# Will this change to a Trainium2 kernel pass its check?

The kernel runs 3 model parts in a row (persimmon, moonl, qwen317) on the 8 cores of one Trainium2 chip. It is written with Tile and Bass and kept as a source tree under src/, which a build step joins into one file. The check builds it, runs it in the instruction-level simulator with the race detector on, and compares the outputs with a reference. The source before the change passes.

## The change

~~~diff
--- a/src/common/exchange.py
+++ b/src/common/exchange.py
@@ -36,27 +36,35 @@
         for lo, hi, tile in chunks:
             last = ex.gather(tile[:], own[:, lo * n : hi * n])
     return chunks, last
-def to_rank0(ctx, stream, slot, mine, whole, behind=None, then=lambda: None):
+def to_rank0(ctx, stream, pieces, whole, behind=None, then=lambda: None):
     tc = ctx.tc
     with tc.collective(replica_groups=GROUP, shared_outs=[whole], sems=1, stream=stream) as cc:
         (got,) = cc.sems
         for arm in tc.SwitchCoreId([mybir.EngineType.Pool], n=128):
-            rank = arm.logical % CORES
+            rank, sent = arm.logical % CORES, []
             if rank:
                 peer = get_cc_xor_peer_info(arm.logical, rank)
-                send = cc.remote_dma(slot(rank), mine, remote_sem=got, pid=peer.peer_pid, routing_id=peer.peer_routing_id,
-                                     dma_engine_mask=peer.peer_dma_mask)
+                for slot, mine in pieces:
+                    sent.append(cc.remote_dma(slot(rank), mine, remote_sem=got, pid=peer.peer_pid, routing_id=peer.peer_routing_id,
+                                              dma_engine_mask=peer.peer_dma_mask))
             else:
                 total = sum(bin(get_cc_xor_peer_info(arm.logical + r, r).peer_dma_mask).count("1") for r in range(1, CORES))
                 cc.wait_entry_barrier(synchronizes=[whole])
-                send = ctx.nc.gpsimd.dma_start(out=slot(0), in_=mine)
-                cc.wait_inc(got, total, acquire=[whole])
+                for slot, mine in pieces:
+                    sent.append(ctx.nc.gpsimd.dma_start(out=slot(0), in_=mine))
+                cc.wait_inc(got, total * len(pieces), acquire=[whole])
                 then()
-            if behind is not None:
+            for send in sent if behind is not None else ():
                 order.after(ctx, send, behind, "others have the DMA engines")
-def publish(ctx, n, mine, tiles, behind):
-    whole = ctx.nc.dram_tensor(f"whole_{n}", [tiles, CORES, OWN, mine.shape[-1]], BF)
+def publish(ctx, name, n, y, blocks, behind=None):
+    count = sum(hi - lo for lo, hi in blocks)
+    whole, at, pieces, stores = ctx.nc.dram_tensor(f"whole_{name}", [count, CORES, OWN, y.shape[-1]], BF), 0, [], []
+    for lo, hi in blocks:
+        part = whole[at : at + hi - lo]
+        one = hi - lo == 1
+        pieces.append((lambda rank, part=part, one=one: part[0, rank] if one else part[:, rank], y[OWN * lo : OWN * hi, :]))
+        stores.append((ctx.outs[n][128 * lo : 128 * hi, :], part.rearrange("i r j f -> (i r j) f")))
+        at += hi - lo
     flat = whole[:, :, :, :].rearrange("i r j f -> (i r j) f")
-    to_rank0(ctx, f"publish_{n}", lambda rank: whole[:, rank, :, :], mine, flat, behind,
-             lambda: ctx.nc.gpsimd.dma_start(out=ctx.outs[n][:, :], in_=flat))
+    to_rank0(ctx, f"publish_{name}", pieces, flat, behind, lambda: [ctx.nc.gpsimd.dma_start(out=out, in_=in_) for out, in_ in stores])
 
--- a/src/common/places.py
+++ b/src/common/places.py
@@ -40,7 +40,7 @@
     "m_mixT": (2, A + 30), "m_one": (1 / 32, *(A + 55 + i / 32 for i in range(16))), "m_sq": (1, A + 38),
     "m_x3": (6, A + 32), "m_n3": (3, A + 39), "m_h3": (2, A + 42), "m_h3_all": (7.5, W + 88.5, W + 91, W + 96),
     "m_hid": (5, A + 44), "m_th": (1.25, A + 10, A + 11.25), "m_gate": (1.25, A + 12.5, A + 13.75),
-    "m_part": (3, A + 55, A + 58), "m_arrived": (3, A, A + 3, A + 6, A + 16, A + 19), "m_y1": (3, W + 116),
+    "m_part": (3, A + 55, A + 58, W + 103.5, W + 88.5), "m_arrived": (3, A, A + 3, A + 6, A + 16, A + 19), "m_y1": (3, W + 116),
 }
 QWEN = {
     "k_past": (4, A + 10, W + 106.5, W + 84, W + 110.5), "v_past": (16, W),
--- a/src/moonl/down.py
+++ b/src/moonl/down.py
@@ -1,12 +1,17 @@
 from src.common.arena import Banks
 from src.common.exchange import Exchange
 from src.common.pipeline import Pipeline
-from src.common.types import ALU, BF, ENGINES, F32, OWN, P
+from src.common.types import ALU, BF, F32, OWN, P
 from src.moonl import config as c
-ORDER = (4, 0, 1, 2, 3)
-def tile(ctx, plan, i, pipe, ring):
-    nc, part, banks = ctx.nc, ctx.tile("m_part", [P, c.WIDTH], BF), [ring.next([P, 512], F32) for _ in range(c.WIDTH // 512)]
-    with pipe.section() as s:
+FIRST = c.TILES - 1
+def begin(ctx, plan):
+    plan.arrived = {i: ctx.tile("m_arrived", [P, c.WIDTH], BF) for i in range(c.TILES)}
+    plan.y, plan.parts = ctx.tile("m_y1", [c.MY_TOKENS, c.WIDTH], BF), {}
+    plan.pipe, plan.ring, plan.sums = Pipeline(ctx, "m_down"), Banks(ctx, "m_down", (0, 1, 2)), Banks(ctx, "m_sum", [6])
+def tile(ctx, plan, i):
+    nc, part = ctx.nc, ctx.tile("m_part", [P, c.WIDTH], BF)
+    banks = [plan.ring.next([P, 512], F32) for _ in range(c.WIDTH // 512)]
+    with plan.pipe.section() as s:
         for a, y in enumerate(banks):
             cols = slice(512 * a, 512 * a + 512)
             for k in range(c.HT):
@@ -17,35 +22,18 @@
             s.add(engine, nc.scalar.mul(part[:, cols], y[:], 0.5) if engine == "act" else nc.vector.tensor_scalar_mul(part[:, cols], y[:], 0.5))
         s.finish([plan.hid, plan.w_down], "full")
         s.finish([part, *banks], "act", "dve")
-    return part
-def collect(ctx, plan, tiles, ring, chunks=range(c.WIDTH // 512), done=None):
-    n = c.MY_TOKENS
-    lo, hi = OWN * min(tiles), OWN * (max(tiles) + 1)
-    for a in (512 * k for k in chunks):
-        y = ring.next([n, 512], F32)
+    plan.parts[i] = part
+def send(ctx, plan, stream, tiles):
+    with Exchange(ctx, [plan.arrived[i][:] for i in tiles], stream) as ex:
+        for i in tiles:
+            ex.scatter(plan.arrived[i][:], plan.parts[i][:], "R (S j) f -> S (R j) f", j=OWN)
+def collect(ctx, plan, tiles, done=lambda a: None):
+    n, lo, hi = c.MY_TOKENS, 32 * (OWN * min(tiles) // 32), OWN * (max(tiles) + 1)
+    for a in range(0, c.WIDTH, 512):
+        y = plan.sums.next([n, 512], F32)
         for t, i in enumerate(tiles):
             ctx.nc.tensor.matmul(y[:], ctx.const.pick_i[:, i, :n], plan.arrived[i][:, a : a + 512], start=t == 0,
                                  stop=t == len(tiles) - 1)
         ctx.nc.vector.tensor_tensor(plan.y[lo:hi, a : a + 512], y[lo:hi, :], plan.x3[lo:hi, a : a + 512], ALU.add)
-        if done:
-            done(a // 512)
-def run(ctx, plan, squares, normed, send):
-    plan.arrived = {i: ctx.tile("m_arrived", [P, c.WIDTH], BF) for i in ORDER}
-    plan.y = ctx.tile("m_y1", [c.MY_TOKENS, c.WIDTH], BF)
-    pipe, ring, sums = Pipeline(ctx, "m_down"), Banks(ctx, "m_down", range(6)), Banks(ctx, "m_sum", [6])
-    def scatter(ex, i, part):
-        ex.scatter(plan.arrived[i][:], part[:], "R (S j) f -> S (R j) f", j=OWN)
-    first, *rest = ORDER
-    with ctx.tc.manual_schedule(engines=ENGINES):
-        with Exchange(ctx, [plan.arrived[first][:]], "m_first") as ex:
-            scatter(ex, first, tile(ctx, plan, first, pipe, ring))
-        parts = [tile(ctx, plan, rest[0], pipe, ring)]
-        collect(ctx, plan, [first], sums, done=squares)
-        normed()
-        parts.append(tile(ctx, plan, rest[1], pipe, ring))
-        send()
-        with Exchange(ctx, [plan.arrived[i][:] for i in rest], "m_down") as ex:
-            for n, i in enumerate(rest):
-                scatter(ex, i, parts[n] if n < 2 else tile(ctx, plan, i, pipe, ring))
-    return [lambda k=k: collect(ctx, plan, rest, sums, (k,)) for k in range(c.WIDTH // 512)]
+        done(a // 512)
 
--- a/src/qwen317/out.py
+++ b/src/qwen317/out.py
@@ -17,7 +17,7 @@
                              start=False, stop=d == 1)
     part = ctx.tile("q_part", [P, 512], BF)
     nc.scalar.copy(part[:], ps[:])
-    exchange.to_rank0(ctx, "out", lambda r: plan.parts[:, r, :], part[:], plan.parts[:])
+    exchange.to_rank0(ctx, "out", [(lambda r: plan.parts[:, r, :], part[:])], plan.parts[:])
 def store(ctx, plan):
     nc = ctx.nc
     y = Banks(ctx, "q_y2", [0]).next([P, 512], F32)
--- a/src/schedule.py
+++ b/src/schedule.py
@@ -2,7 +2,6 @@
 from src.common.arena import Banks
 from src.common.types import ENGINES
 from src.moonl import attention as m_attention
-from src.moonl import config as m
 from src.moonl import down as m_down
 from src.moonl import latent
 from src.moonl import loads as m_loads
@@ -79,35 +78,42 @@
     ctx.stream.hold(plan.hg_arrived)
     q_loads.values(ctx, after)
     m_up.run(ctx, plan)
-    exchange.publish(ctx, 0, plan.y0[:], p.TILES, plan.hg_arrived)
+    exchange.publish(ctx, "0", 0, plan.y0, [(0, p.TILES)], plan.hg_arrived)
     ctx.stage()
+    return lambda: [q_loads.turn_keys(ctx, after, quarter, keys[quarter], Banks(ctx, "kT", [5, 7])) for quarter in (2, 3)]
+def moonl_ends_and_qwen(ctx, before, plan, turn_keys):
     ctx.const.log_and_exp(ctx)
-    def normed():
-        take.normed(ctx, after, plan.y)
-        for quarter in (2, 3):
-            q_loads.turn_keys(ctx, after, quarter, keys[quarter], Banks(ctx, "kT", [7]))
-    sums = m_down.run(ctx, plan, lambda a: take.squares(ctx, after, plan.y, a), normed, lambda: take.send(ctx, after))
-    ctx.stage()
-    return sums
-def qwen(ctx, before, plan, sums):
+    m_down.begin(ctx, before)
     with ctx.tc.manual_schedule(engines=ENGINES):
+        m_down.tile(ctx, before, m_down.FIRST)
+        m_down.send(ctx, before, "m_first", (m_down.FIRST,))
+        m_down.tile(ctx, before, 0)
+        m_down.collect(ctx, before, (m_down.FIRST,), lambda a: take.squares(ctx, plan, before.y, a))
+        take.normed(ctx, plan, before.y)
+        m_down.tile(ctx, before, 1)
+        take.send(ctx, plan)
+        m_down.send(ctx, before, "m_down", (0, 1))
+        turn_keys()
         out.begin(ctx, plan, before.y)
         take.copies(ctx, plan)
         ps = q_heads.project(ctx, plan)
-        sums[0]()
+        m_down.tile(ctx, before, 2)
         q_heads.norm_and_turn(ctx, plan, ps)
-        sums[1]()
         s = q_attention.scores(ctx, plan)
-        sums[2]()
+        m_down.tile(ctx, before, 3)
+        m_down.send(ctx, before, "m_down_2", (2, 3))
+        m_down.collect(ctx, before, (0, 1))
         q_attention.softmax(ctx, plan, s)
         q_attention.mix(ctx, plan)
         out.send(ctx, plan)
-        warm.pe(ctx, 14, plan.w_o[:, 0, :512])
+        warm.pe(ctx, 6, plan.w_o[:, 0, :512])
+        m_down.collect(ctx, before, (2, 3))
         out.store(ctx, plan)
-    exchange.publish(ctx, 1, before.y[:], m.TILES, plan.arrived)
+    exchange.publish(ctx, "1_a", 1, before.y, [(0, 2), (4, 5)])
+    exchange.publish(ctx, "1_b", 1, before.y, [(2, 4)])
 def run(ctx):
     first, second = Persimmon(), Moonl()
     finish, third = persimmon(ctx, first, second)
-    sums = moonl(ctx, second, third, finish)
-    qwen(ctx, second, third, sums)
+    turn_keys = moonl(ctx, second, third, finish)
+    moonl_ends_and_qwen(ctx, second, third, turn_keys)
 
~~~

## Review

The diff adds two places, W + 103.5 and W + 88.5, to m_part in src/common/places.py, and keeps m_down tiles alive into the qwen phase. Which other tiles are placed over those offsets, and where do m_hid, m_arrived and the qwen tiles lie?

~~~text
$ cat -n src/common/places.py | sed -n '1,75p'
1	SBUF_KB = 207.5
2	W, A = 16.5, 145.0
3	def _const(byte, size):
4	    return (size / 1024, byte / 1024)
5	CONST = {
6	    "ident": _const(0, 256), "mask": _const(256, 256), "ones": _const(512, 256), "pick": _const(768, 32),
7	    "vec": _const(800, 480), "eps": (32 / 1024, 1280 / 1024, 1312 / 1024), "own16": _const(1344, 32), "own": _const(1376, 192),
8	    "source": _const(9248, 64), "vec_rows": _const(1632, 256), "vec_raw": _const(1888, 256), "pick_i": _const(2848, 1152),
9	    "stats": (160 / 1024, *((2144 + 160 * i) / 1024 for i in range(4))),
10	    "rows": _const(4000, 4096),
11	    "x_own": _const(8096, 4096),
12	    "q_raw": _const(8096, 1024), "own_row": _const(9120, 64), "head": _const(9184, 32), "head_block": _const(9216, 32),
13	    "table": _const(12192, 3072), "swing": _const(15264, 1536),
14	    "m_turn_k": _const(12192, 512), "m_turn_q": _const(12704, 512), "m_cs": _const(13216, 256),
15	    "q_table": _const(13472, 2048), "of_batch": _const(15520, 1024),
16	}
17	PERSIMMON = {
18	    "w_qkv_in": (24, W + 24), "w_qkv": (24, W),
19	    "w_o": (16, *(W + 24 + 16 * a for a in range(4))),
20	    "w_up": (16, *(W + 88.5 + 16 * m for m in range(2))),
21	    "w_down": (8, W, W + 8, W + 16, W + 120.5),
22	    "h": (24, A), "b_qkv": (1.5, A + 59.5), "bias": (1.5, W + 124.5), "moments": (1 / 32, A + 56.5), "first_moments": (1 / 32, A + 56.625, A + 56.6875), "all_moments": (1 / 4, A + 56.75), "x_mine": (4, A + 47), "b_col": (1, A + 57),
23	    "x": (4, *(W + 88.5 + 4 * i for i in range(6))), "n1": (4, *(W + 112.5 + 4 * i for i in range(3))),
24	    "qT": (6, A + 24), "kT": (3, A + 30), "v": (3, A + 33), "sq": (2, A + 36), "qn": (2, A + 38, A + 40), "turned": (1, A + 42, A + 43),
25	    "tmp": (2, A + 44), "p": (1.5, A + 47, A + 48.5, A + 50), "pT": (1.5, A + 51.5, A + 53, A + 54.5),
26	    "one": (1 / 32, *(A + 56 + i / 32 for i in range(16))), "mix_out": (3, A + 56.5), "mix_in": (3, A + 59.5),
27	    "cs": (0.5, A + 46), "gains": (0.5, A + 46.5),
28	    "x1": (8, A + 24), "n2": (4, A + 32), "h2": (3, A + 36), "h2_all": (9, A, A + 3, A + 9, A + 15),
29	    "hid": (12, A + 39), "relu": (1.5, A + 51, A + 52.5, A + 54), "y0": (4, A + 51),
30	    "part": (6, A + 56, A + 32), "arrived": (6, *(A + 6 * a for a in range(4))),
31	}
32	MOONL = {
33	    "m_w_q": (54, W + 24), "m_w_kv": (10.5, W + 78),
34	    "m_w_lift": (18, W + 88.5), "m_w_kT": (9, W + 106.5),
35	    "m_w_o": (12, W, W + 12, A + 39),
36	    "m_w_gu": (24, W + 24), "m_w_down": (12, W + 48),
37	    "m_n1": (3, W + 115.5), "m_h": (2, W + 118.5), "m_lat_own": (1, W + 120.5), "m_lat": (5, A), "m_latT": (5, A + 5),
38	    "m_qT": (2, A + 10), "m_rot": (1.5, A + 12), "m_t1": (3, A + 13.5), "m_t2": (3, W + 121.5), "m_rotT": (1, W + 124.5),
39	    "m_qL": (5.75, A + 32), "m_p": (1.25, A + 56, A + 57.25, A + 58.5), "m_pT": (2, A + 18, A + 20), "m_mixL": (5.75, A + 24),
40	    "m_mixT": (2, A + 30), "m_one": (1 / 32, *(A + 55 + i / 32 for i in range(16))), "m_sq": (1, A + 38),
41	    "m_x3": (6, A + 32), "m_n3": (3, A + 39), "m_h3": (2, A + 42), "m_h3_all": (7.5, W + 88.5, W + 91, W + 96),
42	    "m_hid": (5, A + 44), "m_th": (1.25, A + 10, A + 11.25), "m_gate": (1.25, A + 12.5, A + 13.75),
43	    "m_part": (3, A + 55, A + 58), "m_arrived": (3, A, A + 3, A + 6, A + 16, A + 19), "m_y1": (3, W + 116),
44	}
45	QWEN = {
46	    "k_past": (4, A + 10, W + 106.5, W + 84, W + 110.5), "v_past": (16, W),
47	    "q_kT": (8, W + 16, A + 24), "q_w_qkv": (16, W + 60), "q_w_o": (8, W + 76),
48	    "q_sums": (1 / 32, A + 61), "q_sq": (1, A + 22.5), "q_n": (4, W + 119), "q_hT_own": (0.5, W + 123), "q_hT": (4, W + 24),
49	    "q_h": (4, W + 31), "q_part": (1, W + 35), "q_arrived": (8, W + 36), "q_y2": (1, W + 44), "q_one": (0.125, W + 45),
50	    "q_qk": (1, W + 45.125), "q_u": (1, W + 46.125), "q_t": (1, W + 47.125), "q_sq2": (1, W + 48.125), "q_qkv": (0.75, W + 49.125),
51	    "q_qm": (1, W + 50), "q_p": (1, W + 51), "q_pT": (1, W + 52), "q_dot": (0.5, W + 53), "q_fresh": (0.0625, W + 53.5),
52	    "q_mix": (0.125, W + 53.625),
53	}
54	PLACES = CONST | PERSIMMON | MOONL | QWEN
~~~

The places show m_w_down at W+48 to W+60, and q_sq2, q_qkv, q_qm, q_p, q_pT, q_dot, q_fresh and q_mix starting between W+48.125 and W+53.625; q_kT has A+24. The diff now puts m_down.tile 2 and 3 among qwen steps, so m_w_down overlap is one hazard, the m_part places and semaphores others. Where are these qwen tiles, w_down, hid and the shared tiles made and used?

~~~text
$ grep -rnE '"(q_sq2|q_qkv|q_qm|q_p|q_pT|q_dot|q_fresh|q_mix|q_qk|q_u|q_t|m_w_down|m_hid|m_part|k_past|m_h3_all|m_n3|m_x3|m_h3|q_kT|q_n|m_y1)"|w_down|plan\.hid' src
src/qwen317/attention.py:9:    qm = ctx.tile("q_qm", [P, c.BATCH, c.PAIR], BF)
src/qwen317/attention.py:16:    dot = ctx.tile("q_dot", [c.ROWS, c.HEAD], F32)
src/qwen317/attention.py:22:    plan.p, plan.fresh = ctx.tile("q_p", [c.ROWS, c.PAST], BF), ctx.tile("q_fresh", [c.ROWS, c.PAIR], BF)
src/qwen317/attention.py:33:    ps, pT = Banks(ctx, "q_pT", [7]).next([P, c.ST, c.ROWS], BF), ctx.tile("q_pT", [P, c.ST, c.ROWS], BF)
src/qwen317/attention.py:37:    out = Banks(ctx, "q_mix", [5]).next([P, 2, c.BATCH], F32)
src/qwen317/attention.py:44:    plan.mix = ctx.tile("q_mix", [P, 3 * c.BATCH], BF)
src/qwen317/loads.py:19:    k_past = ctx.tile("k_past", [P, 4, c.ST, c.HEAD], BF)
src/qwen317/loads.py:24:        plan.kT = [ctx.tile("q_kT", [P, 8, c.PAST], BF) for _ in range(2)]
src/qwen317/take.py:16:    n = plan.n = ctx.tile("q_n", [P, c.WIDTH], BF)
src/qwen317/heads.py:6:    ps = Banks(ctx, "q_qkv", [4]).next([c.ROWS, 4, c.HEAD], F32)
src/qwen317/heads.py:13:    qk, u, t, sq = (ctx.tile(name, [c.ROWS, 2, c.HEAD], F32) for name in ("q_qk", "q_u", "q_t", "q_sq2"))
src/qwen317/heads.py:14:    plan.qkv = ctx.tile("q_qkv", [c.ROWS, 3, c.HEAD], BF)
src/moonl/down.py:8:    nc, part, banks = ctx.nc, ctx.tile("m_part", [P, c.WIDTH], BF), [ring.next([P, 512], F32) for _ in range(c.WIDTH // 512)]
src/moonl/down.py:13:                last = nc.tensor.matmul(y[:], plan.hid[:, k, i].rearrange("p r j -> p (r j)"), plan.w_down[:, k, cols],
src/moonl/down.py:18:        s.finish([plan.hid, plan.w_down], "full")
src/moonl/down.py:34:    plan.y = ctx.tile("m_y1", [c.MY_TOKENS, c.WIDTH], BF)
src/moonl/config.py:15:SHARDS = {"moonl_w_gate": (None, EIGHT), "moonl_w_up": (None, EIGHT), "moonl_w_down": (EIGHT, None)}
src/moonl/up.py:8:    plan.hid = ctx.tile("m_hid", [P, c.HT, c.TILES, CORES, OWN], BF)
src/moonl/up.py:33:        s.finish([plan.hid, *banks, *ths, *gates], "dve")
src/moonl/up.py:43:    out = plan.hid[:, m, :, 4 * half : 4 * half + 4, :].rearrange("p i r j -> p r i j")
src/moonl/loads.py:21:    plan.w_down = ctx.tile("m_w_down", [P, c.HT, c.WIDTH], BF)
src/moonl/loads.py:24:    ctx.stream.rows(plan.w_down, ctx.ins["moonl_w_down"], order="(k p) c -> p k c")
src/moonl/oproj.py:10:    ring = Banks(ctx, "m_x3", [4, 5, 6])
src/moonl/oproj.py:30:    rows, plan.x3 = ctx.tile("m_n3", [n, c.WIDTH], BF), ctx.tile("m_x3", [n, c.WIDTH], F32)
src/moonl/oproj.py:35:    own = ctx.tile("m_h3", [P, c.KT * n], BF)
src/moonl/oproj.py:37:    plan.hg, plan.hg_arrived = gather_chunks(ctx, "m_norm", "m_h3_all", own, n, CHUNKS)
src/common/places.py:21:    "w_down": (8, W, W + 8, W + 16, W + 120.5),
src/common/places.py:36:    "m_w_gu": (24, W + 24), "m_w_down": (12, W + 48),
src/common/places.py:41:    "m_x3": (6, A + 32), "m_n3": (3, A + 39), "m_h3": (2, A + 42), "m_h3_all": (7.5, W + 88.5, W + 91, W + 96),
src/common/places.py:42:    "m_hid": (5, A + 44), "m_th": (1.25, A + 10, A + 11.25), "m_gate": (1.25, A + 12.5, A + 13.75),
src/common/places.py:43:    "m_part": (3, A + 55, A + 58), "m_arrived": (3, A, A + 3, A + 6, A + 16, A + 19), "m_y1": (3, W + 116),
src/common/places.py:46:    "k_past": (4, A + 10, W + 106.5, W + 84, W + 110.5), "v_past": (16, W),
src/common/places.py:47:    "q_kT": (8, W + 16, A + 24), "q_w_qkv": (16, W + 60), "q_w_o": (8, W + 76),
src/common/places.py:48:    "q_sums": (1 / 32, A + 61), "q_sq": (1, A + 22.5), "q_n": (4, W + 119), "q_hT_own": (0.5, W + 123), "q_hT": (4, W + 24),
src/common/places.py:50:    "q_qk": (1, W + 45.125), "q_u": (1, W + 46.125), "q_t": (1, W + 47.125), "q_sq2": (1, W + 48.125), "q_qkv": (0.75, W + 49.125),
src/common/places.py:51:    "q_qm": (1, W + 50), "q_p": (1, W + 51), "q_pT": (1, W + 52), "q_dot": (0.5, W + 53), "q_fresh": (0.0625, W + 53.5),
src/common/places.py:52:    "q_mix": (0.125, W + 53.625),
src/persimmon/down.py:13:                last = nc.tensor.matmul(y[:], plan.hid[:, k, i].rearrange("p r j -> p (r j)"), plan.w_down[a][:, k, :],
src/persimmon/down.py:18:        s.finish([plan.hid, plan.w_down[a]], "full")
src/persimmon/config.py:18:    "persimmon_w_up": (None, EIGHT), "persimmon_b_up": (EIGHT,), "persimmon_w_down": (EIGHT, None),
(44 lines in all)
~~~

The places alone do not show what an overlap does to the order of instructions. Which files hold the arena, the tile call, stage and the release rules that decide whether a qwen tile waits for m_w_down?

~~~text
$ grep -rnE 'def |^class ' src/common
src/common/turn.py:3:def blocks(ctx, ps, rows, first, count, apart=None):
src/common/turn.py:10:def with_gain(ctx, ring, rows, put, gain, bias=None, step=4):
src/common/warm.py:4:def pe(ctx, count, values):
src/common/ctx.py:4:class Ctx:
src/common/ctx.py:5:    def __init__(self, tc, ins, outs):
src/common/ctx.py:10:    def tile(self, name, shape, dtype):
src/common/ctx.py:12:    def stage(self):
src/common/ctx.py:14:    def turn(self):
src/common/arena.py:6:class Arena:
src/common/arena.py:7:    def __init__(self, tc):
src/common/arena.py:11:    def _tag(self, name):
src/common/arena.py:14:    def tile(self, name, shape, dtype):
src/common/arena.py:22:    def bank(self, name, shape, dtype, bank):
src/common/arena.py:24:    def close(self):
src/common/arena.py:26:class Banks:
src/common/arena.py:27:    def __init__(self, ctx, name, banks):
src/common/arena.py:29:    def next(self, shape, dtype):
src/common/stream.py:5:class Stream:
src/common/stream.py:6:    def __init__(self, ctx):
src/common/stream.py:9:    def hold(self, wait):
src/common/stream.py:11:    def load(self, tile, *pieces):
src/common/stream.py:19:    def rows(self, tile, weight, step=None, order="(p k) c -> p k c", view=None):
src/common/stream.py:24:def small(ctx, out, in_, queue="scalar"):
src/common/order.py:4:def behind(ctx, later, earlier, reason):
src/common/order.py:6:def after(ctx, later, earlier, reason):
src/common/evac.py:2:def copy(ctx, out, in_, scale=None, on=None):
src/common/evac.py:14:def affine(ctx, out, in_, scale, bias, on=None):
src/common/consts.py:8:class Consts:
src/common/consts.py:9:    def __init__(self, ctx):
src/common/consts.py:21:    def _load(self, ctx, vectors, queue):
src/common/consts.py:26:    def log_and_exp(self, ctx):
src/common/consts.py:28:    def first(self, ctx):
src/common/consts.py:38:    def rest(self, ctx, behind):
src/common/consts.py:52:    def blocks(self, ctx):
src/common/consts.py:63:    def col(self, name, k):
src/common/consts.py:66:    def raw_cols(self, name, count):
src/common/consts.py:69:    def cols(self, name, count):
src/common/places.py:3:def _const(byte, size):
src/common/exchange.py:5:class Exchange:
src/common/exchange.py:6:    def __init__(self, ctx, outs, stream):
(64 lines in all)
~~~

The grep shows heads.py:13-14 making q_sq2 and q_qkv, attention.py making q_qm, q_dot and q_p, loads.py:21 making w_down as one tile and down.py:13-18 reading it. The grep of src/common lists class Arena at arena.py:6. Does the arena make a tile wait for the tiles beneath it, or check bytes some other way?

~~~text
$ cat -n src/common/arena.py | sed -n '1,50p'
1	from contextlib import ExitStack
2	from src.common.places import PLACES, SBUF_KB
3	KB = 1024
4	BANK = 2 * KB
5	SIZE = {"bfloat16": 2, "float32": 4}
6	class Arena:
7	    def __init__(self, tc):
8	        self.stack, self.count, self.turns = ExitStack(), 0, {}
9	        self.sb = self.stack.enter_context(tc.sbuf_pool(name="arena", bufs=1))
10	        self.ps = self.stack.enter_context(tc.psum_pool(name="banks", bufs=1))
11	    def _tag(self, name):
12	        self.count += 1
13	        return f"{name}_{self.count}"
14	    def tile(self, name, shape, dtype):
15	        size, *slots = PLACES[name]
16	        turn = self.turns[name] = self.turns.get(name, -1) + 1
17	        offset, need = int(slots[turn % len(slots)] * KB), SIZE[dtype.name]
18	        for n in shape[1:]:
19	            need *= n
20	        assert need <= size * KB and offset + need <= SBUF_KB * KB and offset % 32 == 0, (name, need, size, offset)
21	        return self.sb.tile(shape, dtype, name=name, tag=self._tag(name), offset=offset)
22	    def bank(self, name, shape, dtype, bank):
23	        return self.ps.tile(shape, dtype, name=name, tag=self._tag(name), offset=bank * BANK)
24	    def close(self):
25	        self.stack.close()
26	class Banks:
27	    def __init__(self, ctx, name, banks):
28	        self.mem, self.name, self.banks, self.turn = ctx.mem, name, list(banks), 0
29	    def next(self, shape, dtype):
30	        bank = self.banks[self.turn % len(self.banks)]
31	        self.turn += 1
32	        return self.mem.bank(self.name, shape, dtype, bank)
~~~

With q_sq2 and q_qkv (heads.py:13-14) placed by places.py:50 at W+48.125 to W+49.875, inside m_w_down at W+48 to W+60, the order of the writes matters. Which instructions write q_sq2 and q_qkv, and do they lie in norm_and_turn, which the diff puts before m_down.tile 3?

~~~text
$ cat -n src/qwen317/heads.py | sed -n '1,60p'
1	from src.common import norms
2	from src.common.arena import Banks
3	from src.common.types import ACT, ALU, BF, F32
4	from src.qwen317 import config as c
5	def project(ctx, plan):
6	    ps = Banks(ctx, "q_qkv", [4]).next([c.ROWS, 4, c.HEAD], F32)
7	    for k in range(c.KT):
8	        ctx.nc.tensor.matmul(ps[:], plan.h[:, k, :], plan.w_qkv[:, k, :], start=k == 0, stop=k == c.KT - 1)
9	    return ps
10	def norm_and_turn(ctx, plan, ps):
11	    nc = ctx.nc
12	    one = plan.one = ctx.tile("q_one", [c.ROWS, 32], F32)
13	    qk, u, t, sq = (ctx.tile(name, [c.ROWS, 2, c.HEAD], F32) for name in ("q_qk", "q_u", "q_t", "q_sq2"))
14	    plan.qkv = ctx.tile("q_qkv", [c.ROWS, 3, c.HEAD], BF)
15	    nc.vector.tensor_scalar_mul(u[:, 0, :], ps[:, 1, :], plan.head[:, 1:2])
16	    nc.vector.scalar_tensor_tensor(qk[:, 0, :], ps[:, 0, :], plan.head[:, 0:1], u[:, 0, :], ALU.mult, ALU.add)
17	    nc.scalar.copy(qk[:, 1, :], ps[:, 2, :])
18	    for n in range(2):
19	        nc.scalar.activation(sq[:, n, :], qk[:, n, :], ACT.Square, accum_out=one[:, n : n + 1])
20	    norms.inverse_root(ctx, one[:, 2:4], one[:, 0:2], c.EPS, 1.0 / c.HEAD)
21	    nc.scalar.copy(plan.qkv[:, 2, :], ps[:, 3, :])
22	    nc.vector.tensor_tensor(u[:], qk[:], plan.table[:, :, 0, :], ALU.mult)
23	    for lo, other in ((0, 64), (64, 0)):
24	        nc.vector.tensor_tensor(t[:, :, lo : lo + 64], qk[:, :, other : other + 64], plan.table[:, :, 1, lo : lo + 64], ALU.mult)
25	    nc.vector.tensor_tensor(u[:], u[:], t[:], ALU.add)
26	    for n in range(2):
27	        nc.vector.tensor_scalar_mul(plan.qkv[:, n, :], u[:, n, :], one[:, 2 + n : 3 + n])
~~~

The earlier grep put q_qm at attention.py:9, q_dot at 16 and q_p at 22, with places W+50, W+53 and W+51 inside m_w_down. Which of them are written in scores, which the diff also puts before m_down.tile 3?

~~~text
$ cat -n src/qwen317/attention.py | sed -n '1,50p'
1	from src.common import evac
2	from src.common.arena import Banks
3	from src.common.types import ACT, ALU, AX, BF, F32, P
4	from src.qwen317 import config as c
5	def scores(ctx, plan):
6	    nc, one = ctx.nc, plan.one
7	    ps = Banks(ctx, "q_qT", [5]).next([P, c.ROWS], BF)
8	    nc.tensor.transpose(ps[:], plan.qkv[:, 0, :], ctx.const.ident[:])
9	    qm = ctx.tile("q_qm", [P, c.BATCH, c.PAIR], BF)
10	    nc.vector.tensor_tensor(qm[:], ps[:, : c.PAIR].unsqueeze(1).broadcast_to([P, c.BATCH, c.PAIR]), plan.of_batch[:], ALU.mult)
11	    s = Banks(ctx, "q_s", [1]).next([c.ROWS, c.PAST], F32)
12	    for b in range(c.BATCH):
13	        g = b % c.GROUPS
14	        nc.tensor.matmul(s[32 * g : 32 * g + 32, :], qm[:, b, :], plan.kT[b // 8][:, b % 8, :], start=b < c.GROUPS,
15	                         stop=b >= c.BATCH - c.GROUPS)
16	    dot = ctx.tile("q_dot", [c.ROWS, c.HEAD], F32)
17	    nc.vector.tensor_tensor(dot[:], plan.qkv[:, 0, :], plan.qkv[:, 1, :], ALU.mult)
18	    nc.vector.reduce_sum(one[:, 12:13], dot[:], axis=AX.X)
19	    return s
20	def softmax(ctx, plan, s):
21	    nc, one = ctx.nc, plan.one
22	    plan.p, plan.fresh = ctx.tile("q_p", [c.ROWS, c.PAST], BF), ctx.tile("q_fresh", [c.ROWS, c.PAIR], BF)
23	    nc.vector.reduce_max(one[:, 13:14], s[:], axis=AX.X)
24	    nc.vector.tensor_scalar(one[:, 14:15], one[:, 13:14], one[:, 12:13], -1.0, ALU.max, ALU.mult)
25	    nc.scalar.activation(plan.p[:], s[:], ACT.Exp, bias=one[:, 14:15], scale=1.0, accum_out=one[:, 15:16])
26	    nc.scalar.activation(one[:, 16:17], one[:, 12:13], ACT.Exp, bias=one[:, 14:15], scale=1.0)
27	    nc.vector.tensor_tensor(one[:, 17:18], one[:, 15:16], one[:, 16:17], ALU.add)
28	    nc.vector.reciprocal(one[:, 18:19], one[:, 17:18])
29	    nc.vector.tensor_scalar_mul(plan.p[:], plan.p[:], one[:, 18:19])
30	    nc.vector.tensor_scalar(plan.fresh[:], plan.own_row[:], one[:, 16:17], one[:, 18:19], ALU.mult, ALU.mult)
31	def mix(ctx, plan):
32	    nc = ctx.nc
33	    ps, pT = Banks(ctx, "q_pT", [7]).next([P, c.ST, c.ROWS], BF), ctx.tile("q_pT", [P, c.ST, c.ROWS], BF)
34	    for k in range(c.ST):
35	        nc.tensor.transpose(ps[:, k, :], plan.p[:, 128 * k : 128 * k + 128], ctx.const.ident[:])
36	    evac.copy(ctx, pT[:], ps[:])
37	    out = Banks(ctx, "q_mix", [5]).next([P, 2, c.BATCH], F32)
38	    nc.tensor.matmul(out[:].rearrange("p d b -> p (d b)"), plan.qkv[:, 2, :], plan.fresh[:], start=True, stop=False)
39	    by_head = pT[:].rearrange("p k (g d b) -> p k g d b", g=c.GROUPS, d=2)
40	    for b in range(c.BATCH):
41	        for k in range(c.ST):
42	            nc.tensor.matmul(out[:, :, b], plan.v_past[:, b, k, :], by_head[:, k, b % c.GROUPS, :, b], start=False,
43	                             stop=b == c.BATCH - 1 and k == c.ST - 1)
44	    plan.mix = ctx.tile("q_mix", [P, 3 * c.BATCH], BF)
45	    nc.gpsimd.memset(plan.mix[:, c.PAIR :], 0.0)
46	    evac.copy(ctx, plan.mix[:, : c.PAIR], out[:].rearrange("p d b -> p (d b)"))
~~~

The grep showed w_down made at loads.py:21 and loaded at 24, from config and places of 12 KB. How is it loaded, and does any line release it or split it so that a part could be freed before tile 3?

~~~text
$ cat -n src/moonl/loads.py | sed -n '1,40p'
1	import concourse.bass as bass
2	from src.common import evac
3	from src.common.arena import Banks
4	from src.common.stream import small
5	from src.common.types import BF, F32, OWN, P
6	from src.moonl import config as c
7	def q(ctx, plan):
8	    plan.w_kv = ctx.tile("m_w_kv", [P, c.KT, c.LAT + c.ROT], BF)
9	    plan.w_q = ctx.tile("m_w_q", [P, c.KT, c.HEADS, c.HEAD_Q], BF)
10	    ctx.stream.rows(plan.w_kv, ctx.ins["moonl_w_kv"])
11	    ctx.stream.rows(plan.w_q, ctx.ins["moonl_w_q"], 4, view=plan.w_q.rearrange("p k h e -> p k (h e)"))
12	def lift(ctx, plan):
13	    plan.w_lift = ctx.tile("m_w_lift", [P, c.LT, c.HEADS, 256], BF)
14	    ctx.stream.rows(plan.w_lift, ctx.ins["moonl_w_lift"], order="(k p) c -> p k c", view=plan.w_lift.rearrange("p k h e -> p k (h e)"))
15	def o(ctx, plan, a):
16	    tile = ctx.tile("m_w_o", [P, c.KT, 512], BF)
17	    ctx.stream.rows(tile, ctx.ins["moonl_w_o"][:, 512 * a : 512 * a + 512], order="(k p) c -> p k c")
18	    plan.w_o.append(tile)
19	def mlp(ctx, plan):
20	    plan.w_gu = ctx.tile("m_w_gu", [P, 2, c.KT, c.MY_HIDDEN], BF)
21	    plan.w_down = ctx.tile("m_w_down", [P, c.HT, c.WIDTH], BF)
22	    ctx.stream.load(plan.w_gu, *((plan.w_gu[:, n], ctx.ins[f"moonl_w_{name}"].rearrange("(p k) c -> p k c", p=P))
23	                                 for n, name in enumerate(("gate", "up"))))
24	    ctx.stream.rows(plan.w_down, ctx.ins["moonl_w_down"], order="(k p) c -> p k c")
25	def tables(ctx, plan):
26	    nc, n = ctx.nc, c.MY_TOKENS
27	    plan.turn_k, plan.turn_q = ctx.tile("m_turn_k", [n, 2, c.ROT], F32), ctx.tile("m_turn_q", [n, 2, c.ROT], F32)
28	    cs, own16 = ctx.tile("m_cs", [n, 2, 32], BF), ctx.tile("own16", [P, OWN], BF)
29	    plan.own, pid = ctx.tile("own", [P, c.PAIRS, OWN], BF), nc.sync.partition_id()
30	    for i in range(c.TILES):
31	        for k, name in enumerate(("cos", "sin")):
32	            small(ctx, cs[OWN * i : OWN * i + OWN, k, :], ctx.ins[f"moonl_{name}"][bass.ds(pid * OWN + 128 * i, OWN), :], "sync")
33	    small(ctx, own16[:], ctx.const.ident[:, bass.ds(pid * OWN, OWN)], "sync")
34	    nc.vector.tensor_copy(plan.own[:], own16[:].unsqueeze(1).broadcast_to([P, c.PAIRS, OWN]))
35	    for table, factor in ((plan.turn_k, 1.0), (plan.turn_q, c.SCALE)):
36	        for half in range(2):
37	            lo = 32 * half
38	            nc.vector.tensor_scalar_mul(table[:, 0, lo : lo + 32], cs[:, 0, :], factor)
39	            nc.vector.tensor_scalar_mul(table[:, 1, lo : lo + 32], cs[:, 1, :], factor * (2 * half - 1))
40	def turn_lift(ctx, plan):
~~~

loads.py:21 gives w_down one tile with no split, heads.py:19-27 writes q_sq2 and q_qkv, and attention.py:10 and 17 write q_qm and q_dot in scores, all over W+48 to W+60. Arena passes a bare offset and an own tag. What do the docs say of tiles at overlapping offsets, of a release, and of a read of an older tile after that?

~~~text
$ grep -rnE '[Oo]verlap|offset=|[Rr]eleas|[Dd]eadlock' docs
(library or docs, not printed)
~~~

Since heads.py and attention.py tiles lie over m_w_down by places.py:50-52 and arena.py:20 checks size, bounds and alignment but no overlap, the library decides. Where in lib/concourse does the tile allocation find overlapping tiles and report a deadlock or a read of a released tile?

~~~text
$ grep -rnE '[Dd]eadlock|overlapping|released tile|after release|use.after' lib/concourse
(library or docs, not printed)
~~~

The docs grep pointed to docs/trainium-docs/programming-models/02-tile.md:48, where overlapping offsets are permitted and a tile's first write gets waits; the lib grep pointed to the deadlock report in tile_scheduler.py:95-191 and decides nothing more. What happens when an older tile is used after a newer one has been written over its bytes?

~~~text
$ cat -n docs/trainium-docs/programming-models/02-tile.md | sed -n '26,80p'
(library or docs, not printed)
~~~

02-tile.md says a first write waits until tiles written earlier on those bytes have had their last use. attention.py:11 also holds q_s in bank 1 from scores to softmax, a bank of the new m_down ring 0, 1, 2. Does ENGINES include PE, and where does manual_schedule or a section fix the order?

~~~text
$ grep -rnE 'ENGINES|manual_schedule|TILES =|KT =|HT[, ].*=|def section|def finish|class Pipeline' src
src/qwen317/config.py:5:KT = WIDTH // 128
src/qwen317/config.py:11:EIGHT = ("core_a", "core_b", "hbm")
src/moonl/down.py:4:from src.common.types import ALU, BF, ENGINES, F32, OWN, P
src/moonl/down.py:39:    with ctx.tc.manual_schedule(engines=ENGINES):
src/moonl/config.py:6:TILES = TOKENS // 128
src/moonl/config.py:7:KT = WIDTH // 128
src/moonl/config.py:13:HT = MY_HIDDEN // 128
src/moonl/config.py:14:EIGHT = ("core_a", "core_b", "hbm")
src/moonl/attention.py:43:    with ctx.tc.manual_schedule(engines={mybir.EngineType.PE}):
src/schedule.py:3:from src.common.types import ENGINES
src/schedule.py:93:    with ctx.tc.manual_schedule(engines=ENGINES):
src/common/types.py:7:ENGINES = {mybir.EngineType.PE, mybir.EngineType.Activation, mybir.EngineType.DVE}
src/common/pipeline.py:2:class Pipeline:
src/common/pipeline.py:6:    def section(self):
src/common/pipeline.py:26:    def finish(self, tiles, *counters):
src/persimmon/down.py:4:from src.common.types import ALU, BF, CORES, ENGINES, F32, OWN, P
src/persimmon/down.py:8:def section(ctx, plan, a, tiles, part, pipe, ring):
src/persimmon/down.py:31:    def finish(a):
src/persimmon/down.py:35:    with Exchange(ctx, [t[:] for t in plan.arrived], "down") as ex, ctx.tc.manual_schedule(engines=ENGINES):
src/persimmon/config.py:6:TILES = TOKENS // 128
src/persimmon/config.py:7:KT = WIDTH // 128
src/persimmon/config.py:13:HT = MY_HIDDEN // 128
src/persimmon/config.py:14:EIGHT = ("core_a", "core_b", "hbm")
src/persimmon/attention.py:49:    with ctx.tc.manual_schedule(engines={mybir.EngineType.PE}):
~~~

The q_s bank and the w_down bytes both depend on what m_down.tile issues and where. The diff cuts lines 13 to 16 of down.py from view. Which engines write the banks, and which copy them into m_part, in src/moonl/down.py?

~~~text
$ cat -n src/moonl/down.py | sed -n '6,52p'
6	ORDER = (4, 0, 1, 2, 3)
7	def tile(ctx, plan, i, pipe, ring):
8	    nc, part, banks = ctx.nc, ctx.tile("m_part", [P, c.WIDTH], BF), [ring.next([P, 512], F32) for _ in range(c.WIDTH // 512)]
9	    with pipe.section() as s:
10	        for a, y in enumerate(banks):
11	            cols = slice(512 * a, 512 * a + 512)
12	            for k in range(c.HT):
13	                last = nc.tensor.matmul(y[:], plan.hid[:, k, i].rearrange("p r j -> p (r j)"), plan.w_down[:, k, cols],
14	                                        start=k == 0, stop=k == c.HT - 1)
15	            engine = ("act", "dve")[(a + i) % 2]
16	            s.wait(engine, "full", s.add("full", last))
17	            s.add(engine, nc.scalar.mul(part[:, cols], y[:], 0.5) if engine == "act" else nc.vector.tensor_scalar_mul(part[:, cols], y[:], 0.5))
18	        s.finish([plan.hid, plan.w_down], "full")
19	        s.finish([part, *banks], "act", "dve")
20	    return part
21	def collect(ctx, plan, tiles, ring, chunks=range(c.WIDTH // 512), done=None):
22	    n = c.MY_TOKENS
23	    lo, hi = OWN * min(tiles), OWN * (max(tiles) + 1)
24	    for a in (512 * k for k in chunks):
25	        y = ring.next([n, 512], F32)
26	        for t, i in enumerate(tiles):
27	            ctx.nc.tensor.matmul(y[:], ctx.const.pick_i[:, i, :n], plan.arrived[i][:, a : a + 512], start=t == 0,
28	                                 stop=t == len(tiles) - 1)
29	        ctx.nc.vector.tensor_tensor(plan.y[lo:hi, a : a + 512], y[lo:hi, :], plan.x3[lo:hi, a : a + 512], ALU.add)
30	        if done:
31	            done(a // 512)
32	def run(ctx, plan, squares, normed, send):
33	    plan.arrived = {i: ctx.tile("m_arrived", [P, c.WIDTH], BF) for i in ORDER}
34	    plan.y = ctx.tile("m_y1", [c.MY_TOKENS, c.WIDTH], BF)
35	    pipe, ring, sums = Pipeline(ctx, "m_down"), Banks(ctx, "m_down", range(6)), Banks(ctx, "m_sum", [6])
36	    def scatter(ex, i, part):
37	        ex.scatter(plan.arrived[i][:], part[:], "R (S j) f -> S (R j) f", j=OWN)
38	    first, *rest = ORDER
39	    with ctx.tc.manual_schedule(engines=ENGINES):
40	        with Exchange(ctx, [plan.arrived[first][:]], "m_first") as ex:
41	            scatter(ex, first, tile(ctx, plan, first, pipe, ring))
42	        parts = [tile(ctx, plan, rest[0], pipe, ring)]
43	        collect(ctx, plan, [first], sums, done=squares)
44	        normed()
45	        parts.append(tile(ctx, plan, rest[1], pipe, ring))
46	        send()
47	        with Exchange(ctx, [plan.arrived[i][:] for i in rest], "m_down") as ex:
48	            for n, i in enumerate(rest):
49	                scatter(ex, i, parts[n] if n < 2 else tile(ctx, plan, i, pipe, ring))
50	    return [lambda k=k: collect(ctx, plan, rest, sums, (k,)) for k in range(c.WIDTH // 512)]
~~~

Hazards: m_w_down bytes and bank 1 both form a cycle; the m_part places, the split publish and its counts stay open. Does the check stop on a cycle of waits?

## Verdict

1. The change moves m_down.tile 2 and 3 among the qwen steps: tile 3 now follows norm_and_turn and scores. Before, m_down.run issued every tile before norm_and_turn and scores.
2. Bytes: places.py:36 puts m_w_down at W+48 to W+60; places.py:50 puts q_sq2 at W+48.125 and q_qkv at W+49.125; q_qm and q_dot (51) also lie inside. loads.py:21 makes w_down one tile, and down.py:13 reads it in tile 3.
3. 02-tile.md:48 makes a first write wait for the last use of older tiles on its bytes. So heads.py:19 (Activation, q_sq2) and heads.py:21 (q_qkv) wait for tile 3's matmuls. On PE, in the hand order of schedule.py:93 and types.py:7, those stand behind the transpose of qkv at attention.py:8, which needs q_qkv. This is a cycle.
4. Banks: attention.py:11 puts q_s in bank 1, read by softmax at 23 and 25. The new ring (0, 1, 2) gives tile 3 all three banks, so its bank 1 matmul waits for softmax. The DVE and Activation copies of tile 3 (down.py:15-17) stand ahead of softmax in the same hand order. This is a second cycle.
5. Open: the new m_part places, the split publish and its semaphore counts, the 32-row start of collect, and section and finish in pipeline.py. They weigh less, since the build likely stops first on steps 3 and 4.

Forecast: deadlock.

## The check

~~~text
tile_stack_persimmon_moonl_qwen317.py: 44 modules, 1574 lines
E   concourse.bass_interp.DeadlockException: Deadlock detected!
E   Tile q_mix_4320 (needed by I-4321, InstMemset from src/qwen317/attention.py:45) is waiting for a slot of tag 'q_mix_564' of pool 'arena' (bufs=1); live tiles on the bytes of that tag's free slots: m_w_down_2890.
E   Tile q_sq2_4151 (needed by I-4156, InstActivation from src/qwen317/heads.py:19) is waiting for a slot of tag 'q_sq2_546' of pool 'arena' (bufs=1); live tiles on the bytes of that tag's free slots: m_w_down_2890.
E   Tile q_t_4150 (needed by I-4162, InstTensorTensor from src/qwen317/heads.py:24) is waiting for a slot of tag 'q_t_545' of pool 'arena' (bufs=1); live tiles on the bytes of that tag's free slots: m_w_down_2890.
E   If tiles on the same bytes must be live at the same time, give one of them other bytes, for example with offset= or a larger ring window.
Core 0 deadlocked waiting for tile slot q_mix_4320 (space=SB, bytes=12288, tag=Some("q_mix_564_arena_95")) in I-4321
Core 0 deadlocked waiting for tile slot q_sq2_4151 (space=SB, bytes=131072, tag=Some("q_sq2_546_arena_95")) in I-4156
Core 0 deadlocked waiting for tile slot q_t_4150 (space=SB, bytes=131072, tag=Some("q_t_545_arena_95")) in I-4162
(cores stuck: [0]; every core's waits and its program are in check.log)
1 failed
~~~

## Finding the cause

The check stops at the build because m_w_down is live under q_mix, q_sq2 and q_t; q_t at W + 47.125 was not counted before and ends at W + 48.125. The bank 1 cycle is not named by this message but stands on the lines. Which banks does each PSUM tile take, and so where could q_s go?

~~~text
$ grep -rnE 'Banks\(|\.bank\(' src
src/qwen317/attention.py:7:    ps = Banks(ctx, "q_qT", [5]).next([P, c.ROWS], BF)
src/qwen317/attention.py:11:    s = Banks(ctx, "q_s", [1]).next([c.ROWS, c.PAST], F32)
src/qwen317/attention.py:33:    ps, pT = Banks(ctx, "q_pT", [7]).next([P, c.ST, c.ROWS], BF), ctx.tile("q_pT", [P, c.ST, c.ROWS], BF)
src/qwen317/attention.py:37:    out = Banks(ctx, "q_mix", [5]).next([P, 2, c.BATCH], F32)
src/qwen317/take.py:21:    spread, ps = plan.n[OWN, :].rearrange("t (p k) -> t k p", k=c.KT), Banks(ctx, "q_hT", [7]).next([P, c.KT, c.BATCH], BF)
src/qwen317/heads.py:6:    ps = Banks(ctx, "q_qkv", [4]).next([c.ROWS, 4, c.HEAD], F32)
src/qwen317/out.py:7:    plan.part_ps, plan.parts = Banks(ctx, "q_o", [3]).next([P, 512], F32), ctx.tile("q_arrived", [P, CORES, 512], BF)
src/qwen317/out.py:23:    y = Banks(ctx, "q_y2", [0]).next([P, 512], F32)
src/moonl/latent.py:22:    turn.with_gain(ctx, Banks(ctx, "m_turn", [6, 7]), plan.n1, lambda k: plan.h[:, k, :], "moonl_g_a")
src/moonl/latent.py:25:    ps = Banks(ctx, "m_kv", [0]).next([n, c.LAT + c.ROT], F32)
src/moonl/latent.py:39:    plan.latT, ring = ctx.tile("m_latT", [P, c.LT + 1, c.TOKENS], BF), Banks(ctx, "m_latT", [6, 7])
src/moonl/down.py:10:    plan.pipe, plan.ring, plan.sums = Pipeline(ctx, "m_down"), Banks(ctx, "m_down", (0, 1, 2)), Banks(ctx, "m_sum", [6])
src/moonl/query.py:7:    plan.qT, ring = ctx.tile("m_qT", [P, c.HEADS, n], BF), Banks(ctx, "m_q", [4, 5])
src/moonl/query.py:16:    rot, ring = ctx.tile("m_rot", [n, c.HEADS, c.ROT], BF), Banks(ctx, "m_rot", [1, 2])
src/moonl/query.py:26:    ps = Banks(ctx, "m_rotT", [3]).next([P, c.PAIRS, n], BF)
src/moonl/query.py:32:    plan.qL, ring = ctx.tile("m_qL", [P, c.LT, c.TILES, 2, c.PAIRS, 16], BF), Banks(ctx, "m_qL", [0, 1, 2, 4, 5])
src/moonl/up.py:9:    ring = Banks(ctx, "m_gu", range(2, 2 + RING))
src/moonl/attention.py:33:    one_bank, two_banks = Banks(ctx, "m_s", [0, 1, 2, 3]), Banks(ctx, "m_s2", [0, 2])
src/moonl/attention.py:34:    ps_t, ps_m, waiting, pTs = Banks(ctx, "m_pT", [4, 5]), Banks(ctx, "m_mix", [6, 7]), [], {}
src/moonl/attention.py:65:    plan.mixT, ring = ctx.tile("m_mixT", [P, c.HEADS, n], BF), Banks(ctx, "m_lift", [0, 2])
src/moonl/loads.py:41:    plan.w_kT, ring = ctx.tile("m_w_kT", [P, c.HEADS, c.LAT], BF), Banks(ctx, "m_kT", [7, 6])
src/moonl/oproj.py:10:    ring = Banks(ctx, "m_x3", [4, 5, 6])
src/moonl/oproj.py:36:    turn.with_gain(ctx, Banks(ctx, "m_turn3", [0, 1]), rows, lambda k: own[:, k * n : k * n + n], "moonl_g_m", step=2)
src/schedule.py:73:    ring = Banks(ctx, "kT", [2, 3])
src/schedule.py:83:    return lambda: [q_loads.turn_keys(ctx, after, quarter, keys[quarter], Banks(ctx, "kT", [5, 7])) for quarter in (2, 3)]
src/common/warm.py:5:    ps = Banks(ctx, "warm", [BANK]).next([P, 512], F32)
src/common/arena.py:32:        return self.mem.bank(self.name, shape, dtype, bank)
src/common/consts.py:60:        turned = ctx.mem.bank("vecT", [P, count], BF, 7)
src/persimmon/down.py:30:    pipe, ring, sums = Pipeline(ctx, "down"), Banks(ctx, "down", range(6)), Banks(ctx, "sum", [6])
src/persimmon/ln2.py:28:    own, ring = ctx.tile("h2", [P, c.KT * n], BF), Banks(ctx, "turn2", [6, 7])
src/persimmon/up.py:10:    ring = Banks(ctx, "up", range(RING))
src/persimmon/attention.py:33:    ps_qk, ps_v, ps_t, ps_m = (Banks(ctx, name, [bank]) for name, bank in (("qk", 0), ("v", 1), ("turn", 6), ("mix", 7)))
src/persimmon/attention.py:34:    one_bank, two_banks, ps_ln = Banks(ctx, "s", [2, 3, 4]), Banks(ctx, "s2", [2, 4]), Banks(ctx, "ln1", [5])
src/persimmon/attention.py:35:    early, waiting, turned_p, turned, normed = Banks(ctx, "ln1", [2, 3, 4, 5]), [], [], {}, {}
src/persimmon/attention.py:62:        qkv.bias_rows(ctx, plan, Banks(ctx, "bias", [6, 7]))
src/persimmon/oproj.py:7:    ring, plan.x1_ps = Banks(ctx, "x1_ps", [0, 1, 2, 3]), []
~~~

Besides banks, the issue order decides which live ranges cross tile 2 and tile 3. How do the changed lines of src/schedule.py order the turn_keys, take, out, heads and down steps, and which waits do they pass?

~~~text
$ cat -n src/schedule.py | sed -n '50,120p'
50	    if a == 1:
51	        m_loads.turn_lift(ctx, plan)
52	def moonl_begins(ctx, before, plan, a):
53	    plan.y0 = before.y
54	    if a < latent.CHUNKS:
55	        latent.squares(ctx, plan, a)
56	    if a == latent.CHUNKS - 1:
57	        latent.norm(ctx, plan)
58	def moonl(ctx, plan, after, finish_before):
59	    latent.turn_own(ctx, plan)
60	    latent.project(ctx, plan)
61	    query.run(ctx, plan)
62	    finish_before()
63	    ctx.stream.hold(plan.lat_arrived)
64	    keys = [q_loads.keys(ctx, quarter) for quarter in range(4)]
65	    m_loads.mlp(ctx, plan)
66	    q_loads.weights(ctx, after)
67	    latent.turn_all(ctx, plan)
68	    m_attention.run(ctx, plan)
69	    m_attention.lift(ctx, plan)
70	    ctx.stage()
71	    m_oproj.run(ctx, plan)
72	    ctx.stage()
73	    ring = Banks(ctx, "kT", [2, 3])
74	    for quarter in (0, 1):
75	        q_loads.turn_keys(ctx, after, quarter, keys[quarter], ring)
76	    ctx.stage()
77	    q_loads.gain(ctx, after)
78	    ctx.stream.hold(plan.hg_arrived)
79	    q_loads.values(ctx, after)
80	    m_up.run(ctx, plan)
81	    exchange.publish(ctx, "0", 0, plan.y0, [(0, p.TILES)], plan.hg_arrived)
82	    ctx.stage()
83	    return lambda: [q_loads.turn_keys(ctx, after, quarter, keys[quarter], Banks(ctx, "kT", [5, 7])) for quarter in (2, 3)]
84	def moonl_ends_and_qwen(ctx, before, plan, turn_keys):
85	    ctx.const.log_and_exp(ctx)
86	    m_down.begin(ctx, before)
87	    with ctx.tc.manual_schedule(engines=ENGINES):
88	        m_down.tile(ctx, before, m_down.FIRST)
89	        m_down.send(ctx, before, "m_first", (m_down.FIRST,))
90	        m_down.tile(ctx, before, 0)
91	        m_down.collect(ctx, before, (m_down.FIRST,), lambda a: take.squares(ctx, plan, before.y, a))
92	        take.normed(ctx, plan, before.y)
93	        m_down.tile(ctx, before, 1)
94	        take.send(ctx, plan)
95	        m_down.send(ctx, before, "m_down", (0, 1))
96	        turn_keys()
97	        out.begin(ctx, plan, before.y)
98	        take.copies(ctx, plan)
99	        ps = q_heads.project(ctx, plan)
100	        m_down.tile(ctx, before, 2)
101	        q_heads.norm_and_turn(ctx, plan, ps)
102	        s = q_attention.scores(ctx, plan)
103	        m_down.tile(ctx, before, 3)
104	        m_down.send(ctx, before, "m_down_2", (2, 3))
105	        m_down.collect(ctx, before, (0, 1))
106	        q_attention.softmax(ctx, plan, s)
107	        q_attention.mix(ctx, plan)
108	        out.send(ctx, plan)
109	        warm.pe(ctx, 6, plan.w_o[:, 0, :512])
110	        m_down.collect(ctx, before, (2, 3))
111	        out.store(ctx, plan)
112	    exchange.publish(ctx, "1_a", 1, before.y, [(0, 2), (4, 5)])
113	    exchange.publish(ctx, "1_b", 1, before.y, [(2, 4)])
114	def run(ctx):
115	    first, second = Persimmon(), Moonl()
116	    finish, third = persimmon(ctx, first, second)
117	    turn_keys = moonl(ctx, second, third, finish)
118	    moonl_ends_and_qwen(ctx, second, third, turn_keys)
~~~

The section and finish rules were left open in the review. What does a section of src/common/pipeline.py give as the order of the matmuls and copies in m_down.tile, and does it count across sections?

~~~text
$ cat -n src/common/pipeline.py | sed -n '1,50p'
1	ENGINE = {"act": "scalar", "dve": "vector"}
2	class Pipeline:
3	    def __init__(self, ctx, name, counters=("full", "act", "dve")):
4	        self.ctx, self.name, self.sections = ctx, name, 0
5	        self.sem = {c: ctx.tc.alloc_semaphore(f"{name}_{c}") for c in counters}
6	    def section(self):
7	        self.sections += 1
8	        return Section(self)
9	class Section:
10	    def __init__(self, pipe):
11	        self.nc, self.sem, self.done = pipe.ctx.nc, pipe.sem, {}
12	        self.count = dict.fromkeys(pipe.sem, 0)
13	        self.guard = pipe.ctx.tc.tile_critical(name=f"{pipe.name}_{pipe.sections}", done=self.done)
14	    def __enter__(self):
15	        self.guard.__enter__()
16	        return self
17	    def __exit__(self, *error):
18	        return self.guard.__exit__(*error)
19	    def add(self, counter, instruction):
20	        instruction.then_inc(self.sem[counter], 1)
21	        self.count[counter] += 1
22	        return self.count[counter]
23	    def wait(self, engine, counter, count):
24	        if count > 0:
25	            getattr(self.nc, ENGINE.get(engine, engine)).wait_ge(self.sem[counter], count)
26	    def finish(self, tiles, *counters):
27	        for c in counters:
28	            if self.count[c]:
29	                self.done.setdefault((self.sem[c], self.count[c]), []).extend(tiles)
~~~

The out steps straddle the moved tiles: begin comes before tile 2 and store after collect. Which banks and tiles do begin, send and store in src/qwen317/out.py hold, and for how long?

~~~text
$ cat -n src/qwen317/out.py | sed -n '1,45p'
1	from src.common import exchange
2	from src.common.arena import Banks
3	from src.common.types import BF, CORES, F32, P
4	from src.qwen317 import config as c
5	from src.qwen317.take import OWN
6	def begin(ctx, plan, y1):
7	    plan.part_ps, plan.parts = Banks(ctx, "q_o", [3]).next([P, 512], F32), ctx.tile("q_arrived", [P, CORES, 512], BF)
8	    ctx.nc.gpsimd.memset(plan.parts[:], 0.0)
9	    for a in range(4):
10	        lo = 512 * a % c.BEFORE
11	        ctx.nc.tensor.matmul(plan.part_ps[32 * a : 32 * a + 32, :], plan.source[OWN, :], y1[OWN, lo : lo + 512], start=True, stop=False)
12	def send(ctx, plan):
13	    nc, ps = ctx.nc, plan.part_ps
14	    for d in range(2):
15	        for a in range(4):
16	            nc.tensor.matmul(ps[32 * a : 32 * a + 32, :], plan.mix[:, 16 * d : 16 * d + 32], plan.w_o[:, d, 512 * a : 512 * a + 512],
17	                             start=False, stop=d == 1)
18	    part = ctx.tile("q_part", [P, 512], BF)
19	    nc.scalar.copy(part[:], ps[:])
20	    exchange.to_rank0(ctx, "out", [(lambda r: plan.parts[:, r, :], part[:])], plan.parts[:])
21	def store(ctx, plan):
22	    nc = ctx.nc
23	    y = Banks(ctx, "q_y2", [0]).next([P, 512], F32)
24	    for r in range(CORES):
25	        nc.tensor.matmul(y[:], ctx.const.ident[:], plan.parts[:, r, :], start=r == 0, stop=r == CORES - 1)
26	    y2 = ctx.tile("q_y2", [P, 512], BF)
27	    nc.vector.tensor_copy(y2[:], y[:])
28	    for a in range(4):
29	        (nc.sync, nc.scalar)[a % 2].dma_start(out=ctx.outs[2][:, 512 * a : 512 * a + 512], in_=y2[32 * a : 32 * a + 16, :])
~~~

The take steps run between m_down tiles 0, 1 and 2. Which tiles and banks do squares, normed, send and copies in src/qwen317/take.py use, and could they cross the ring 0, 1, 2?

~~~text
$ cat -n src/qwen317/take.py | sed -n '1,60p'
1	from src.common import exchange, norms
2	from src.common.arena import Banks
3	from src.common.types import ACT, ALU, BF, CORES, F32, P
4	from src.qwen317 import config as c
5	OWN = slice(64, 80)
6	def squares(ctx, plan, y1, a):
7	    if a == 0:
8	        plan.sums = ctx.tile("q_sums", [P, 8], F32)
9	    sq = ctx.tile("q_sq", [P, 512], BF)
10	    ctx.nc.scalar.activation(sq[OWN, :], y1[OWN, 512 * a : 512 * a + 512], ACT.Square, accum_out=plan.sums[OWN, a : a + 1])
11	def normed(ctx, plan, y1):
12	    nc, s = ctx.nc, plan.sums
13	    nc.vector.scalar_tensor_tensor(s[OWN, 3:4], s[OWN, 0:1], 2.0, s[OWN, 1:2], ALU.mult, ALU.add)
14	    nc.vector.tensor_tensor(s[OWN, 4:5], s[OWN, 3:4], s[OWN, 2:3], ALU.add)
15	    norms.inverse_root(ctx, s[OWN, 5:6], s[OWN, 4:5], c.EPS, 1.0 / c.WIDTH, OWN)
16	    n = plan.n = ctx.tile("q_n", [P, c.WIDTH], BF)
17	    nc.vector.tensor_scalar_mul(n[OWN, : c.BEFORE], y1[OWN, :], s[OWN, 5:6])
18	    nc.vector.tensor_copy(n[OWN, c.BEFORE :], n[OWN, : c.WIDTH - c.BEFORE])
19	def send(ctx, plan):
20	    nc = ctx.nc
21	    spread, ps = plan.n[OWN, :].rearrange("t (p k) -> t k p", k=c.KT), Banks(ctx, "q_hT", [7]).next([P, c.KT, c.BATCH], BF)
22	    for k in range(c.KT):
23	        nc.tensor.transpose(ps[:, k, :], spread[:, k, :], ctx.const.ident[OWN, OWN])
24	    own, plan.hT = ctx.tile("q_hT_own", [P, c.KT * c.BATCH], BF), ctx.tile("q_hT", [P, CORES, c.KT * c.BATCH], BF)
25	    nc.vector.tensor_copy(own[:], ps[:].rearrange("p k b -> p (k b)"))
26	    plan.arrived = exchange.gather(ctx, "take", plan.hT[:], own[:])
27	def copies(ctx, plan):
28	    plan.h = ctx.tile("q_h", [P, c.KT, c.ROWS], BF)
29	    got = plan.hT[:, c.SOURCE, :].rearrange("p (k b) -> p k b", b=c.BATCH)
30	    for lo, engine in ((0, ctx.nc.vector.tensor_copy), (8, ctx.nc.scalar.copy)):
31	        out = plan.h[:, lo : lo + 8, :].rearrange("p k (r b) -> p k r b", b=c.BATCH)
32	        engine(out, got[:, lo : lo + 8, :].unsqueeze(2).broadcast_to([P, 8, c.ROWS // c.BATCH, c.BATCH]))
~~~

The reads showed bank 4 empties at heads.py:21, before scores, and bank 3 holds q_o, 5 q_qT and q_mix, 6 m_sum, 7 q_pT; a section is one tile_critical. In places.py, W + 91.5 to W + 103.5 holds from Moonl m_w_lift and m_h3_all, and no Qwen tile. Do the moved tiles and q_s in bank 4 end both cycles?

The message names q_sq2, q_t and q_mix, each waiting for bytes of the live m_w_down, which spans W + 48 to W + 60 (places.py:36). q_t spans W + 47.125 to W + 48.125, and the tiles from q_sq2 to q_mix lie within it (places.py:50-52). The diff moved m_down.tile 3 to schedule.py:103, behind norm_and_turn and scores. Activation cannot write q_sq2 at heads.py:19 until the last matmul on w_down, while PE in hand order first needs q_qkv for the transpose at attention.py:8. A second cycle stands on the lines though unreported: tile 3 takes banks 0, 1 and 2, while q_s keeps bank 1 (attention.py:11) until softmax, and the DVE copies of tile 3 stand ahead of softmax in that order.

~~~diff
--- a/src/common/places.py
+++ b/src/common/places.py
@@ -47,9 +47,9 @@
     "q_kT": (8, W + 16, A + 24), "q_w_qkv": (16, W + 60), "q_w_o": (8, W + 76),
     "q_sums": (1 / 32, A + 61), "q_sq": (1, A + 22.5), "q_n": (4, W + 119), "q_hT_own": (0.5, W + 123), "q_hT": (4, W + 24),
     "q_h": (4, W + 31), "q_part": (1, W + 35), "q_arrived": (8, W + 36), "q_y2": (1, W + 44), "q_one": (0.125, W + 45),
-    "q_qk": (1, W + 45.125), "q_u": (1, W + 46.125), "q_t": (1, W + 47.125), "q_sq2": (1, W + 48.125), "q_qkv": (0.75, W + 49.125),
-    "q_qm": (1, W + 50), "q_p": (1, W + 51), "q_pT": (1, W + 52), "q_dot": (0.5, W + 53), "q_fresh": (0.0625, W + 53.5),
-    "q_mix": (0.125, W + 53.625),
+    "q_qk": (1, W + 45.125), "q_u": (1, W + 46.125), "q_t": (1, W + 92), "q_sq2": (1, W + 93), "q_qkv": (0.75, W + 94),
+    "q_qm": (1, W + 95), "q_p": (1, W + 96), "q_pT": (1, W + 97), "q_dot": (0.5, W + 98), "q_fresh": (0.0625, W + 98.5),
+    "q_mix": (0.125, W + 98.625),
 }
 PLACES = CONST | PERSIMMON | MOONL | QWEN
 
--- a/src/qwen317/attention.py
+++ b/src/qwen317/attention.py
@@ -8,7 +8,7 @@
     nc.tensor.transpose(ps[:], plan.qkv[:, 0, :], ctx.const.ident[:])
     qm = ctx.tile("q_qm", [P, c.BATCH, c.PAIR], BF)
     nc.vector.tensor_tensor(qm[:], ps[:, : c.PAIR].unsqueeze(1).broadcast_to([P, c.BATCH, c.PAIR]), plan.of_batch[:], ALU.mult)
-    s = Banks(ctx, "q_s", [1]).next([c.ROWS, c.PAST], F32)
+    s = Banks(ctx, "q_s", [4]).next([c.ROWS, c.PAST], F32)
     for b in range(c.BATCH):
         g = b % c.GROUPS
         nc.tensor.matmul(s[32 * g : 32 * g + 32, :], qm[:, b, :], plan.kT[b // 8][:, b % 8, :], start=b < c.GROUPS,
~~~

The build likely gets past both cycles: no tile named in the message lies on m_w_down, and q_s leaves the ring of m_down. The run then likely passes. The weakest point is the split publish and its semaphore counts, which this patch leaves as they are.

~~~text
tile_stack_persimmon_moonl_qwen317.py: 44 modules, 1574 lines
Relative error of output 0 in the simulator: 3.826e-03
Relative error of output 1 in the simulator: 5.262e-03
Relative error of output 2 in the simulator: 5.652e-03
1 passed
~~~

The fix was run again with one part left out at a time (lines of the changed kernel):
- src/common/places.py:50: needed; without it: E   concourse.bass_interp.DeadlockException: Deadlock detected!
- src/qwen317/attention.py:11: needed; without it: E   concourse.bass_interp.DeadlockException: Deadlock detected!

## Why

The change issued m_down.tile 3 after norm_and_turn and scores. Its matmuls read m_w_down, whose bytes lie under q_sq2, q_qkv and part of q_t. Activation's writes of q_sq2 and then q_qkv waited for them, while PE, in hand order, first had to transpose q_qkv. The build's message names m_w_down under q_mix, q_sq2 and q_t. Separately, q_s kept bank 1 until softmax; tile 3 needed that bank, and its DVE copies stood ahead of softmax. The fix passed; leaving out either the places.py part or attention.py:11 brought a deadlock. Those runs print no tile, so the details of the bank cycle rest on the code.

For m_w_down and bank 1, a deadlock came where the newer tile's first write was issued before the older tile's last use; the check passed where that use came first or the places were apart.

Read before the verdict: src/common/places.py:1-75, src/common/arena.py:1-50, src/qwen317/heads.py:1-60, src/qwen317/attention.py:1-50, src/moonl/loads.py:1-40, docs/trainium-docs/programming-models/02-tile.md:26-80, src/moonl/down.py:6-52.
